# Will this change to a Trainium2 kernel pass its check?

The kernel runs 3 model parts in a row (gpt2xl, stablelm, starcoder3) on the 8 cores of one Trainium2 chip. It is written with Tile and Bass and kept as a source tree under src/, which a build step joins into one file. The check builds it, runs it in the instruction-level simulator with the race detector on, and compares the outputs with a reference. The source before the change passes.

## The change

~~~diff
--- /dev/null
+++ b/src/memory.py
@@ -0,0 +1,34 @@
+from src.common.arena import Arena, Region, dtype_bytes
+from src.common.context import BF16
+from src.gpt2xl import plan as first
+from src.stablelm import plan as second
+from src.starcoder3 import plan as third
+PHASES = ["ln1", "qkv", "attn", "ob", "dn", "mlpB", "l2n", "l2a", "l2b", "l3a", "l3b", "l3c"]
+ALL = "ln1", "l3c"
+RINGS = {
+    "acc": [(0, 1), (1, 1)], "acc3": [(0, 1), (1, 1), (7, 1)], "pair": [(0, 2)],
+    "tr": [(2, 1)], "turns": [(2, 1), (1, 1)], "mix": [(3, 1)],
+    "wide": [(4, 2), (6, 2)], "half": [(4, 1), (6, 1)], "quad": [(4, 1), (5, 1), (6, 1), (7, 1)], "odd": [(5, 1), (7, 1)], "triple": [(4, 3)],
+}
+FIRST, MIDDLE = first.BOXES, first.MIDDLE_BOXES
+SECOND = second.BOXES | third.EARLY_BOXES
+THIRD = first.LATE_BOXES | third.BOXES
+COMMON = [
+    Region("ones", 256, *ALL), Region("ident", 256, *ALL), Region("causal", 256, "ln1", "attn"),
+    Region("stack16", 32, *ALL), Region("stack8", 32, *ALL), Region("gates", 4, *ALL, 6),
+    *(Region(f"vec{i}", 256, *ALL) for i in range(4)), *(Region(f"vec{i}_rows", 128, "ln1", "qkv") for i in range(4)),
+    *(Region("ln_" + n, b, "ln1", "mlpB", 4) for n, b in (("stats", 128), ("mv", 16), ("bits", 8), ("var", 8), ("sums", 12))),
+]
+def regions():
+    boxes = [Region("box_" + n, box_bytes(s, *t), a, b) for n, (s, a, b, *t) in (FIRST | MIDDLE | SECOND | THIRD).items()]
+    return COMMON + first.REGIONS + second.REGIONS + third.REGIONS + boxes
+def arena(tc, stack):
+    return Arena(tc, stack, regions(), PHASES, RINGS)
+def tiles(cx, boxes):
+    return {n: cx.arena.tile("box_" + n, s, *(t or [BF16])) for n, (s, _, _, *t) in boxes.items()}
+def box_bytes(shape, dtype=BF16):
+    size = dtype_bytes(dtype)
+    for n in shape[1:]:
+        size *= n
+    return size
+
--- a/src/schedule.py
+++ b/src/schedule.py
@@ -1,71 +1,39 @@
 from contextlib import ExitStack
 from types import SimpleNamespace
-from src.common.arena import Arena, Region, dtype_bytes
+from src import memory
 from src.common.consts import Consts, Vectors
 from src.common.context import BF16, Context
 from src.common.exchange import Exchange
 from src.common.pipeline import Pipeline
 from src.common.stream import Stream, gate
-from src.common.weave import by_hand, chain, part, run as run_stages, steps, weave
+from src.common.weave import by_hand, chain, part, run as run_all, steps, weave
 from src.gpt2xl import attention, head24, ln1, ln2, mlp_down, mlp_up, oproj, plan, qkv
 from src.gpt2xl.config import D, STEPS
+from src.memory import tiles
 from src.stablelm import down as down2, gate_up, norm as norm2, output as output2, plan as plan2
 from src.stablelm.config import D as D2
 from src.starcoder3 import cache, mix, norm as norm3, oproj as oproj3, plan as plan3, qkv as qkv3, scores
-PHASES = ["ln1", "qkv", "attn", "ob", "dn", "mlpB", "l2n", "l2a", "l2b", "l3a", "l3b", "l3c"]
-RINGS = {"acc": [(0, 1), (1, 1)], "acc3": [(0, 1), (1, 1), (7, 1)], "tr": [(2, 1)], "turns": [(2, 1), (1, 1)], "mix": [(3, 1)], "wide": [(4, 2), (6, 2)], "half": [(4, 1), (6, 1)],
-         "quad": [(4, 1), (5, 1), (6, 1), (7, 1)], "odd": [(5, 1), (7, 1)], "triple": [(4, 3)], "pair": [(0, 2)]}
-BOXES2 = plan2.BOXES | plan3.EARLY_BOXES
-BOXES3 = plan.LATE_BOXES | plan3.BOXES
-ALL_BOXES = plan.BOXES | plan.MIDDLE_BOXES | BOXES2 | BOXES3
-COMMON = [
-    Region("ones", 256, "ln1", "l3c"), Region("ident", 256, "ln1", "l3c"), Region("causal", 256, "ln1", "attn"),
-    Region("stack16", 32, "ln1", "l3c"), Region("stack8", 32, "ln1", "l3c"), *(Region(f"vec{i}", 256, "ln1", "l3c") for i in range(4)), *(Region(f"vec{i}_rows", 128, "ln1", "qkv") for i in range(4)),
-    Region("gates", 4, "ln1", "l3c", 6), *(Region("ln_" + n, b, "ln1", "mlpB", 4) for n, b in (("stats", 128), ("mv", 16), ("bits", 8), ("var", 8), ("sums", 12))),
-]
 def run(tc, ins, outs):
     cx = Context(tc, ins, outs)
     cx.core, cx.parts, cx.gates = tc.nc.partition_id(), 0, 0
     with ExitStack() as stack:
-        boxes = [Region("box_" + n, shape_bytes(s, *t), a, b) for n, (s, a, b, *t) in ALL_BOXES.items()]
-        cx.arena = Arena(tc, stack, COMMON + plan.REGIONS + plan2.REGIONS + plan3.REGIONS + boxes, PHASES, RINGS)
-        cx.stream, cx.pipeline = Stream(cx), Pipeline(cx)
-        layers(cx)
-def layers(cx):
-    nc = cx.nc
-    st, st2, st3 = SimpleNamespace(x={}, w3=[], x2={}, hid={}, sums={}, mix={}, rows={}), SimpleNamespace(wgu=[], parts=[]), SimpleNamespace()
-    vectors = start_loads(cx, st)
-    with by_hand(cx):
-        first_half(cx, st, st2, st3, vectors)
-        gathered = nc.dram_tensor("y0_gathered", [4, 128, D], BF16)
-        gathered1 = nc.dram_tensor("y1_gathered", [2, 128, D2], BF16)
-        cx.ex.open(tiles(cx, plan.MIDDLE_BOXES), plan.MIDDLE_PUSHES)
-        st.y0 = {j: cx.ex.boxes[f"y0_{j}"] if j < 2 else gathered[j - 2] for j in range(6)}
-        st.y0T = cx.arena.tile("y0T", [128, 13, 96], BF16)
-        norm = ln2.chunk(cx, st, "B")
-        steps(norm, 1)
-        weave(mlp_up.chunk(cx, st, "A", (2, 2, 2)), (norm, 2))
-        plan3.key_loads(cx, st3)
-        cache.start(cx, st3)
-        keys = cache.run(cx, st3)
-        run_stages(mlp_down.tiles(cx, st, "A", (0, 1)), mlp_up.local(cx, st, "B"))
-        steps(keys, 3)
-        up, finish = mlp_up.chunk(cx, st, "B", (2, 1, 3)), mlp_down.finish(cx, st, "A", (0, 1))
-        weave(up, finish)
-        run_stages(keys)
-        cx.ex.open(tiles(cx, BOXES2), plan2.PUSHES + plan3.EARLY_PUSHES)
-        norm = norm2.run(cx, st2, st.y0)
-        steps(norm, 1)
-        plan2.down_loads(cx, st2, after=gate(cx))
-        plan3.query_loads(cx, st3)
-        plan3.key_value_loads(cx, st3)
-        run_stages(norm, gate_up.run(cx, st2))
-        qkv3.rotation(cx, st3)
-        run_stages(down2.run(cx, st2, ("spec16", "spec8")))
-        down2.scatter(cx, st2)
-        cx.ex.open(tiles(cx, BOXES3) | {"y0_rest": gathered[:], "y1_gathered": gathered1[:]}, plan.LATE_PUSHES + plan2.LATE_PUSHES + plan3.PUSHES)
-        third_layer(cx, st, st2, st3)
-    cx.ex.close()
+        cx.arena = memory.arena(tc, stack)
+        cx.stream, cx.pipeline, cx.ex = Stream(cx), Pipeline(cx), Exchange(cx)
+        st, st2, st3 = SimpleNamespace(x={}, w3=[], x2={}, hid={}, sums={}, mix={}, rows={}), SimpleNamespace(wgu=[], parts=[]), SimpleNamespace()
+        cx.ex.open(tiles(cx, memory.FIRST), plan.PUSHES)
+        vectors = start_loads(cx, st)
+        gathered = [tc.nc.dram_tensor(n, shape, BF16) for n, shape in (("y0_gathered", [4, 128, D]), ("y1_gathered", [2, 128, D2]))]
+        with by_hand(cx):
+            first_half(cx, st, st2, st3, vectors)
+            cx.ex.open(tiles(cx, memory.MIDDLE), plan.MIDDLE_PUSHES)
+            st.y0 = {j: cx.ex.boxes[f"y0_{j}"] if j < 2 else gathered[0][j - 2] for j in range(6)}
+            second_half(cx, st, st3)
+            cx.ex.open(tiles(cx, memory.SECOND), plan2.PUSHES + plan3.EARLY_PUSHES)
+            second_layer(cx, st, st2, st3)
+            boxes = tiles(cx, memory.THIRD) | {"y0_rest": gathered[0][:], "y1_gathered": gathered[1][:]}
+            cx.ex.open(boxes, plan.LATE_PUSHES + plan2.LATE_PUSHES + plan3.PUSHES)
+            third_layer(cx, st, st2, st3)
+        cx.ex.close()
 def start_loads(cx, st):
     cx.vec = Vectors()
     vectors = [cx.vec.load(cx, "vec0", plan.early_vectors(cx))]
@@ -82,8 +50,6 @@
     plan.o_loads(cx, st)
     plan.up_loads(cx, st)
     ln1.start(cx, st)
-    cx.ex = Exchange(cx)
-    cx.ex.open(tiles(cx, plan.BOXES), plan.PUSHES)
     qkv.start(cx, st)
     oproj.start(cx, st)
     head24.start(cx, st)
@@ -93,9 +59,9 @@
     statistics = ln1.statistics(cx, st)
     steps(statistics, 1)
     cx.vec.turn(cx, vectors[0])
-    run_stages(ln1.normalize(cx, st, a))
+    run_all(ln1.normalize(cx, st, a))
     steps(statistics, 1)
-    run_stages(ln1.columns(cx, st, a, "quad"), statistics)
+    run_all(ln1.columns(cx, st, a, "quad"), statistics)
     qkv.third_head(cx, st)
     vectors += [cx.vec.load(cx, f"vec{i + 1}", v(cx)) for i, v in enumerate((plan.late_vectors, plan2.vectors, plan3.vectors))]
     weave(qkv.chunk(cx, st, a), ln1.normalize(cx, st, ("own",)))
@@ -116,29 +82,44 @@
     norm, project = ln2.chunk(cx, st, "A"), oproj.chunk(cx, st, "B")
     steps(norm, 4)
     steps(project, 1)
-    run_stages(norm, project, mlp_up.local(cx, st, "A"))
+    run_all(norm, project, mlp_up.local(cx, st, "A"))
     plan2.gate_up_loads(cx, st2, (2, 3), after=gate(cx))
+def second_half(cx, st, st3):
+    norm = ln2.chunk(cx, st, "B")
+    steps(norm, 1)
+    weave(mlp_up.chunk(cx, st, "A", (2, 2, 2)), (norm, 2))
+    plan3.key_loads(cx, st3)
+    cache.start(cx, st3)
+    keys = cache.run(cx, st3)
+    st.y0T = cx.arena.tile("y0T", [128, 13, 96], BF16)
+    run_all(mlp_down.tiles(cx, st, "A", (0, 1)), mlp_up.local(cx, st, "B"))
+    steps(keys, 3)
+    weave(mlp_up.chunk(cx, st, "B", (2, 1, 3)), mlp_down.finish(cx, st, "A", (0, 1)))
+    run_all(keys)
+def second_layer(cx, st, st2, st3):
+    norm = norm2.run(cx, st2, st.y0)
+    steps(norm, 1)
+    plan2.down_loads(cx, st2, after=gate(cx))
+    plan3.query_loads(cx, st3)
+    plan3.key_value_loads(cx, st3)
+    run_all(norm, gate_up.run(cx, st2))
+    qkv3.rotation(cx, st3)
+    run_all(down2.run(cx, st2, ("spec16", "spec8")))
+    down2.scatter(cx, st2)
 def third_layer(cx, st, st2, st3):
     tile = lambda j, ring="acc": mlp_down.tiles(cx, st, "B", (j,), ring)
-    run_stages(tile(2))
+    run_all(tile(2))
     norm = norm3.run(cx, st3, st.y0[0])
     steps(norm, 1)
     plan3.value_loads(cx, st3, after=gate(cx))
     plan3.o_loads(cx, st3)
     output = output2.run(cx, st2, st.rows["A"])
     weave((norm, 3), part(output, 2))
-    run_stages(norm3.residual(cx, st3), qkv3.run(cx, st3), output, tile(3))
+    run_all(norm3.residual(cx, st3), qkv3.run(cx, st3), output, tile(3))
     weave((chain(scores.queries(cx, st3), scores.new_keys(cx, st3), scores.run(cx, st3)), 3), tile(4, "acc3"))
-    run_stages(tile(5), mlp_down.finish(cx, st, "B", (2, 3)))
+    run_all(tile(5), mlp_down.finish(cx, st, "B", (2, 3)))
     finish = mlp_down.finish(cx, st, "B", (4, 5))
     weave((mix.run(cx, st3), 4), part(finish, 1))
-    run_stages(finish)
-    run_stages(mix.columns(cx, st3), oproj3.run(cx, st3))
-def tiles(cx, boxes):
-    return {n: cx.arena.tile("box_" + n, s, *(t or [BF16])) for n, (s, _, _, *t) in boxes.items()}
-def shape_bytes(shape, dtype=BF16):
-    size = dtype_bytes(dtype)
-    for n in shape[1:]:
-        size *= n
-    return size
+    run_all(finish)
+    run_all(mix.columns(cx, st3), oproj3.run(cx, st3))
 
~~~

## Review

The diff moves the creation of Exchange and the first cx.ex.open ahead of start_loads, moves the y0T tile after cache.run, and reorders the regions. This read of src/schedule.py is to show: which calls stood before Exchange in the old order?

~~~text
$ cat -n src/schedule.py | sed -n '66,125p'
66	        cx.ex.open(tiles(cx, BOXES3) | {"y0_rest": gathered[:], "y1_gathered": gathered1[:]}, plan.LATE_PUSHES + plan2.LATE_PUSHES + plan3.PUSHES)
67	        third_layer(cx, st, st2, st3)
68	    cx.ex.close()
69	def start_loads(cx, st):
70	    cx.vec = Vectors()
71	    vectors = [cx.vec.load(cx, "vec0", plan.early_vectors(cx))]
72	    plan.qkv_load(cx, st, 0, "sync")
73	    ln1.load(cx, st, (0, 1), ("scalar",))
74	    cx.consts = Consts(cx)
75	    ln1.load(cx, st, ("own",))
76	    plan.qkv_load(cx, st, 1, "scalar")
77	    plan.small_loads(cx, st)
78	    plan.qkv_load(cx, st, 2, "sync")
79	    ln1.load(cx, st, (2, 3), ("scalar",))
80	    ln1.load(cx, st, (4, 5))
81	    plan.last_head_loads(cx, st)
82	    plan.o_loads(cx, st)
83	    plan.up_loads(cx, st)
84	    ln1.start(cx, st)
85	    cx.ex = Exchange(cx)
86	    cx.ex.open(tiles(cx, plan.BOXES), plan.PUSHES)
87	    qkv.start(cx, st)
88	    oproj.start(cx, st)
89	    head24.start(cx, st)
90	    return vectors
91	def first_half(cx, st, st2, st3, vectors):
92	    a, b, c = STEPS
93	    statistics = ln1.statistics(cx, st)
94	    steps(statistics, 1)
95	    cx.vec.turn(cx, vectors[0])
96	    run_stages(ln1.normalize(cx, st, a))
97	    steps(statistics, 1)
98	    run_stages(ln1.columns(cx, st, a, "quad"), statistics)
99	    qkv.third_head(cx, st)
100	    vectors += [cx.vec.load(cx, f"vec{i + 1}", v(cx)) for i, v in enumerate((plan.late_vectors, plan2.vectors, plan3.vectors))]
101	    weave(qkv.chunk(cx, st, a), ln1.normalize(cx, st, ("own",)))
102	    attend = attention.tiles(cx, st, a)
103	    weave(ln1.columns(cx, st, "own", "odd"), part(attend, 2))
104	    weave(chain(ln1.normalize(cx, st, b), ln1.columns(cx, st, b, "odd")), part(attend, 3))
105	    second = chain(ln1.normalize(cx, st, c), ln1.columns(cx, st, c, "odd"))
106	    weave(qkv.chunk(cx, st, b), (attend, 2), (second, 2))
107	    last = chain(head24.project(cx, st), ln1.residual(cx, st))
108	    weave(qkv.chunk(cx, st, c), (attention.tiles(cx, st, b), 2), last)
109	    plan.down_loads(cx, st)
110	    plan2.gate_up_loads(cx, st2, (0, 1))
111	    for v in vectors[1:]:
112	        cx.vec.turn(cx, v)
113	    ln2.start(cx, st)
114	    mlp_up.start(cx, st)
115	    weave(attention.tiles(cx, st, c, "turns"), chain(head24.attend(cx, st), oproj.chunk(cx, st, "A")))
116	    norm, project = ln2.chunk(cx, st, "A"), oproj.chunk(cx, st, "B")
117	    steps(norm, 4)
118	    steps(project, 1)
119	    run_stages(norm, project, mlp_up.local(cx, st, "A"))
120	    plan2.gate_up_loads(cx, st2, (2, 3), after=gate(cx))
121	def third_layer(cx, st, st2, st3):
122	    tile = lambda j, ring="acc": mlp_down.tiles(cx, st, "B", (j,), ring)
123	    run_stages(tile(2))
124	    norm = norm3.run(cx, st3, st.y0[0])
125	    steps(norm, 1)
~~~

Lines 70 to 86 of src/schedule.py show that the vector, weight and x loads, Consts and ln1.start stood before Exchange and open. The read of src/common/exchange.py is to show: what do the constructor and open of Exchange emit?

~~~text
$ cat -n src/common/exchange.py | sed -n '1,80p'
1	from src.common.context import CORES
2	class Exchange:
3	    def __init__(self, cx):
4	        self.cx, self.boxes, self.opened, self.used = cx, {}, None, 0
5	    def open(self, boxes, pushes):
6	        self.close()
7	        self.boxes.update(boxes)
8	        self.opened = self.cx.tc.collective(replica_groups=[list(range(CORES))], shared_outs=list(boxes.values()), sems=pushes)
9	        self.cc, self.used = self.opened.__enter__(), 0
10	    def close(self):
11	        if self.opened:
12	            self.opened.__exit__(None, None, None)
13	    def push(self, dst, src, pattern, mode, **sizes):
14	        sem = self.cc.sems[self.used]
15	        self.used += 1
16	        inc = self.cc.remote_dma_broadcast_einops(dst, src, remote_sem=sem, sizes=sizes or None, **{mode: pattern})
17	        self.cc.wait_inc(sem, inc, acquire=[dst])
18	    def scatter_rows(self, dst, src):
19	        self.push(dst, src, "R (S a) c -> S (R a) c", "rearrange", S=CORES, a=src.shape[0] // CORES)
20	    def scatter_side(self, dst, src):
21	        self.push(dst, src, "R (S a) c -> S a R c", "rearrange", S=CORES, a=src.shape[0] // CORES)
22	    def gather_rows(self, dst, src):
23	        self.push(dst, src, "R a c -> S (R a) c", "repeat")
24	    def gather_side(self, dst, src):
25	        self.push(dst, src, "R a c -> S a R c", "repeat")
~~~

The diff also changes the Arena call and the order in which tiles are made. This read of src/common/arena.py is to show: how are offsets given to regions?

~~~text
$ cat -n src/common/arena.py | sed -n '1,80p'
1	import random
2	from dataclasses import dataclass
3	PARTITION_BYTES = 212_480
4	BANK_BYTES = 2048
5	@dataclass(frozen=True)
6	class Region:
7	    name: str
8	    bytes: int
9	    first: str
10	    last: str
11	    slots: int = 1
12	    @property
13	    def span(self):
14	        return -(-self.bytes // 32) * 32 * self.slots
15	def place(regions, live, rank):
16	    placed, offsets, top = [], {}, 0
17	    for r in sorted(regions, key=rank):
18	        a, b = live[r.name]
19	        at = 0
20	        for lo, hi, first, last in placed:
21	            if first <= b and a <= last and lo < at + r.span:
22	                at = max(at, hi)
23	        offsets[r.name] = at
24	        top = max(top, at + r.span)
25	        placed.append((at, at + r.span, a, b))
26	        placed.sort()
27	    return offsets, top
28	def fit(regions, phases, tries=400):
29	    live = {r.name: (phases.index(r.first), phases.index(r.last)) for r in regions}
30	    best = None
31	    for seed in range(tries):
32	        shake = random.Random(seed)
33	        weight = {r.name: r.span * (1 + (seed > 0) * shake.uniform(-0.6, 0.6)) for r in regions}
34	        offsets, top = place(regions, live, lambda r: (-weight[r.name], r.name))
35	        if best is None or top < best[1]:
36	            best = offsets, top
37	        if top <= PARTITION_BYTES:
38	            return best
39	    raise AssertionError(f"SBUF plan needs {best[1]} bytes per partition")
40	class Arena:
41	    def __init__(self, tc, stack, regions, phases, rings):
42	        self.regions = {r.name: r for r in regions}
43	        self.offsets, self.top = fit(regions, phases)
44	        self.sbuf = stack.enter_context(tc.sbuf_pool(name="arena", bufs=1))
45	        self.psum = stack.enter_context(tc.psum_pool(name="banks", bufs=1))
46	        self.rings, self.turn, self.made = rings, dict.fromkeys(rings, 0), 0
47	    def tile(self, name, shape, dtype, slot=0, at=0):
48	        r = self.regions[name]
49	        size = dtype_bytes(dtype)
50	        for n in shape[1:]:
51	            size *= n
52	        assert at + size <= r.bytes and slot < r.slots, (name, shape, at + size, r.bytes)
53	        self.made += 1
54	        where = self.offsets[name] + slot * (r.span // r.slots) + at
55	        return self.sbuf.tile(list(shape), dtype, offset=where, name=f"{name}_{self.made}", tag=f"{name}_{self.made}")
56	    def bank(self, ring, shape, dtype):
57	        runs = self.rings[ring]
58	        first, count = runs[self.turn[ring] % len(runs)]
59	        self.turn[ring] += 1
60	        size = dtype_bytes(dtype)
61	        for n in shape[1:]:
62	            size *= n
63	        assert size <= count * BANK_BYTES, (ring, shape)
64	        self.made += 1
65	        return self.psum.tile(list(shape), dtype, offset=first * BANK_BYTES, name=f"{ring}_{self.made}", tag=f"{ring}_{self.made}")
66	def dtype_bytes(dtype):
67	    return 4 if "32" in str(dtype) else 2
~~~

Exchange.__init__ lines 3-4 emit nothing; open lines 5-9 enters a collective over the boxes. In src/common/arena.py, place lines 15-27 separates overlapping phase windows, while fit line 33 draws its shake in list order, which the diff alters. Which windows do the first boxes and y0T have, and who reads y0T?

~~~text
$ grep -rnE 'y0T|BOXES *=|"(ln1|qkv|attn|ob|dn|mlpB)", *"' src
src/starcoder3/plan.py:11:    Region("kn", BLOCKS * 128 * 2, "ob", "mlpB", 6), Region("kT3", PAIRS * KEYS * 2, "ob", "l3b"), Region("v3", BLOCKS * 128 * 2, "l3a", "l3c", PAIRS),
src/starcoder3/plan.py:20:EARLY_BOXES = {"spec16": ([128, Y1], "l2n", "l3a"), "spec8": ([64, Y1], "l2n", "l3a")}
src/starcoder3/plan.py:21:BOXES = {"q3": ([24, OWN_COLS], "l3a", "l3b"), "kv3": ([1, 3, 2, 8, 32], "l3a", "l3c"), "m3": ([24, 8, OWN_COLS], "l3a", "l3c"),
src/schedule.py:15:PHASES = ["ln1", "qkv", "attn", "ob", "dn", "mlpB", "l2n", "l2a", "l2b", "l3a", "l3b", "l3c"]
src/schedule.py:20:ALL_BOXES = plan.BOXES | plan.MIDDLE_BOXES | BOXES2 | BOXES3
src/schedule.py:22:    Region("ones", 256, "ln1", "l3c"), Region("ident", 256, "ln1", "l3c"), Region("causal", 256, "ln1", "attn"),
src/schedule.py:23:    Region("stack16", 32, "ln1", "l3c"), Region("stack8", 32, "ln1", "l3c"), *(Region(f"vec{i}", 256, "ln1", "l3c") for i in range(4)), *(Region(f"vec{i}_rows", 128, "ln1", "qkv") for i in range(4)),
src/schedule.py:24:    Region("gates", 4, "ln1", "l3c", 6), *(Region("ln_" + n, b, "ln1", "mlpB", 4) for n, b in (("stats", 128), ("mv", 16), ("bits", 8), ("var", 8), ("sums", 12))),
src/schedule.py:44:        st.y0T = cx.arena.tile("y0T", [128, 13, 96], BF16)
src/gpt2xl/plan.py:6:LN2_PHASES = {"A": ("attn", "attn"), "B": ("ob", "ob")}
src/gpt2xl/plan.py:8:    Region("x", 3200, "ln1", "qkv", 5), Region("n", 3200, "ln1", "qkv", 3), Region("xo", 3200, "ln1", "qkv"), Region("no", 3200, "ln1", "qkv"),
src/gpt2xl/plan.py:9:    Region("hT", 19968, "ln1", "qkv"), Region("hTo", 2496, "ln1", "qkv"), Region("xbT", 4992, "ln1", "attn"),
src/gpt2xl/plan.py:10:    Region("w3", 4992, "ln1", "qkv", 3), Region("w2", 3328, "ln1", "qkv"), Region("w24", 4992, "ln1", "qkv"), Region("wo", 41600, "ln1", "attn"),
src/gpt2xl/plan.py:11:    Region("wup", 19968, "ln1", "mlpB"), Region("wupL", 6656, "ln1", "dn"),
src/gpt2xl/plan.py:12:    Region("wdn", 19200, "attn", "l3c"), Region("wdnL", 6400, "attn", "l3c"),
src/gpt2xl/plan.py:13:    Region("qk", 1536, "ln1", "attn", 5), Region("v", 2304, "ln1", "attn"),
src/gpt2xl/plan.py:14:    Region("p", 1536, "qkv", "attn", 3), Region("pt", 1536, "qkv", "attn", 2), Region("mixr", 384, "qkv", "attn", 2),
src/gpt2xl/plan.py:15:    Region("small", 32, "ln1", "l3c", 9),
src/gpt2xl/plan.py:16:    Region("p24", 1536, "attn", "attn"), Region("pt24", 1536, "attn", "attn"),
src/gpt2xl/plan.py:17:    Region("kvr", 256, "qkv", "attn"), Region("q24", 192, "ln1", "attn"), Region("k24", 1536, "ln1", "attn"),
src/gpt2xl/plan.py:18:    Region("mask24", 1536, "qkv", "attn"), Region("keys24", 3072, "ln1", "qkv"), Region("tok24", 4, "ln1", "qkv"),
src/gpt2xl/plan.py:19:    Region("mixT", 2496, "ln1", "attn"), Region("h2o", 2496, "attn", "dn"),
src/gpt2xl/plan.py:20:    Region("hidA", 3072, "ob", "dn"), Region("hidB", 6144, "mlpB", "l3c"), Region("hidL", 384, "attn", "l3c"),
src/gpt2xl/plan.py:21:    Region("part", 4096, "dn", "l3c", 3), Region("xd", 4992, "attn", "l3c"),
src/gpt2xl/plan.py:22:    Region("y0T", 2496, "dn", "l3c"), Region("y0r", 3200, "dn", "l3c"), Region("y0rB", 3200, "l3b", "l3c", 2),
src/gpt2xl/plan.py:23:    Region("bv", 384, "ln1", "qkv"), Region("bkv", 256, "ln1", "qkv"),
src/gpt2xl/plan.py:24:    Region("ln2A_x", 4 * 13 * 32, "attn", "attn"), Region("ln2B_x", 4 * 13 * 64, "attn", "ob"),
src/gpt2xl/plan.py:28:BOXES = {"stats1": ([128, 6, 2], "ln1", "qkv", F32), "kv24": ([96, 8, 128], "ln1", "attn"), "mix": ([128, 8, QKV], "ln1", "attn"), "h2A": ([128, 8, 13, 32], "ln1", "ob")}
src/gpt2xl/plan.py:29:MIDDLE_BOXES = {"stats2": ([128, 2, 2], "ob", "l2n", F32), "h2B": ([128, 8, 13, 64], "ob", "mlpB"), **{f"part{j}": ([128, D], "ob", "mlpB") for j in (0, 1)},
src/gpt2xl/plan.py:30:                "y0_0": ([128, D], "ob", "l3a"), "y0_1": ([128, D], "ob", "l2n")}
src/gpt2xl/plan.py:31:LATE_BOXES = {f"part{j}": ([128, D], "l3a", "l3c") for j in range(2, 6)}
src/gpt2xl/mlp_down.py:22:    split_rows(lambda a, b, c: nc.vector.tensor_tensor(a, b, c, ALU.add), st.y0T[:, :, own], y, st.xd[:, :, own])
src/gpt2xl/mlp_down.py:25:    down.columns_to_rows(cx, rows, st.y0T[:, :, own], KT)
src/stablelm/plan.py:8:    Region("wgu", 16 * WIDTH * 2, "attn", "l2a"), Region("wdn2", 6 * D * 2, "l2n", "l2b"),
src/stablelm/plan.py:13:BOXES = {"d2_0": ([128, D], "l2n", "l3c"), "d2_1": ([128, D], "l2n", "l3c")}
~~~

The first boxes come from plan.BOXES, imported by the diff as src.gpt2xl.plan. This read is to show: which shapes, windows and loads does src/gpt2xl/plan.py give to the regions and boxes?

~~~text
$ cat -n src/gpt2xl/plan.py | sed -n '1,75p'
1	import numpy as np
2	from src.common.arena import Region
3	from src.common.context import BF16, F32
4	from src.common.stream import Weights
5	from src.gpt2xl.config import CHUNKS, D, FF_LOCAL, FF_OWN, LAST_HEAD, QKV, own_span, span
6	LN2_PHASES = {"A": ("attn", "attn"), "B": ("ob", "ob")}
7	REGIONS = [
8	    Region("x", 3200, "ln1", "qkv", 5), Region("n", 3200, "ln1", "qkv", 3), Region("xo", 3200, "ln1", "qkv"), Region("no", 3200, "ln1", "qkv"),
9	    Region("hT", 19968, "ln1", "qkv"), Region("hTo", 2496, "ln1", "qkv"), Region("xbT", 4992, "ln1", "attn"),
10	    Region("w3", 4992, "ln1", "qkv", 3), Region("w2", 3328, "ln1", "qkv"), Region("w24", 4992, "ln1", "qkv"), Region("wo", 41600, "ln1", "attn"),
11	    Region("wup", 19968, "ln1", "mlpB"), Region("wupL", 6656, "ln1", "dn"),
12	    Region("wdn", 19200, "attn", "l3c"), Region("wdnL", 6400, "attn", "l3c"),
13	    Region("qk", 1536, "ln1", "attn", 5), Region("v", 2304, "ln1", "attn"),
14	    Region("p", 1536, "qkv", "attn", 3), Region("pt", 1536, "qkv", "attn", 2), Region("mixr", 384, "qkv", "attn", 2),
15	    Region("small", 32, "ln1", "l3c", 9),
16	    Region("p24", 1536, "attn", "attn"), Region("pt24", 1536, "attn", "attn"),
17	    Region("kvr", 256, "qkv", "attn"), Region("q24", 192, "ln1", "attn"), Region("k24", 1536, "ln1", "attn"),
18	    Region("mask24", 1536, "qkv", "attn"), Region("keys24", 3072, "ln1", "qkv"), Region("tok24", 4, "ln1", "qkv"),
19	    Region("mixT", 2496, "ln1", "attn"), Region("h2o", 2496, "attn", "dn"),
20	    Region("hidA", 3072, "ob", "dn"), Region("hidB", 6144, "mlpB", "l3c"), Region("hidL", 384, "attn", "l3c"),
21	    Region("part", 4096, "dn", "l3c", 3), Region("xd", 4992, "attn", "l3c"),
22	    Region("y0T", 2496, "dn", "l3c"), Region("y0r", 3200, "dn", "l3c"), Region("y0rB", 3200, "l3b", "l3c", 2),
23	    Region("bv", 384, "ln1", "qkv"), Region("bkv", 256, "ln1", "qkv"),
24	    Region("ln2A_x", 4 * 13 * 32, "attn", "attn"), Region("ln2B_x", 4 * 13 * 64, "attn", "ob"),
25	    *(Region("ln2" + c + s, n * own_span(c)[1] * 13, *LN2_PHASES[c]) for c in CHUNKS for s, n in (("_t", 4), ("_sq", 2))),
26	    *(Region("ln2" + c + s, 4 * own_span(c)[1], *LN2_PHASES[c]) for c in CHUNKS for s in ("_mean", "_rstd", "_bits")),
27	]
28	BOXES = {"stats1": ([128, 6, 2], "ln1", "qkv", F32), "kv24": ([96, 8, 128], "ln1", "attn"), "mix": ([128, 8, QKV], "ln1", "attn"), "h2A": ([128, 8, 13, 32], "ln1", "ob")}
29	MIDDLE_BOXES = {"stats2": ([128, 2, 2], "ob", "l2n", F32), "h2B": ([128, 8, 13, 64], "ob", "mlpB"), **{f"part{j}": ([128, D], "ob", "mlpB") for j in (0, 1)},
30	                "y0_0": ([128, D], "ob", "l3a"), "y0_1": ([128, D], "ob", "l2n")}
31	LATE_BOXES = {f"part{j}": ([128, D], "l3a", "l3c") for j in range(2, 6)}
32	PUSHES, MIDDLE_PUSHES, LATE_PUSHES = 1 + 1 + 6 + 1, 1 + 2 + 2 + 1, 8
33	def early_vectors(cx):
34	    v = {k[7:]: a for k, a in cx.ins.items() if k.startswith("gpt2xl_")}
35	    q, k = v["b_q"], v["b_k"]
36	    return [("g_a", [(0, 0, v["g_a"])]), ("b_a", [(0, 0, v["b_a"])]), ("q01", [(0, 0, q[cx.own(0, QKV, 128)])]), ("k01", [(0, 0, k[cx.own(0, QKV, 128)])]),
37	            ("q2", [(0, 0, q[cx.own(128, QKV, 64)]), (1, 0, k[cx.own(128, QKV, 64)])]), ("q24", [(0, 0, q[LAST_HEAD:])]), ("b_o", [(0, 0, v["b_o"])])]
38	def late_vectors(cx):
39	    v = {k[7:]: a for k, a in cx.ins.items() if k.startswith("gpt2xl_")}
40	    return [*((n, [(0, 0, v[n])]) for n in ("g_m", "b_m", "b_down")), ("b_up", [(0, 0, v["b_up"][cx.own(0, FF_OWN, FF_OWN)])]),
41	            ("b_upL", [(0, 0, v["b_up"][8 * FF_OWN :])])]
42	def small_loads(cx, st):
43	    ins, load = cx.ins, cx.nc.gpsimd.dma_start
44	    st.bv = cx.arena.tile("bv", [128, QKV], BF16)
45	    load(st.bv, ins["gpt2xl_b_v"][cx.own(0, QKV, QKV)].partition_broadcast(128))
46	    st.bkv = cx.arena.tile("bkv", [96, 2, 64], BF16)
47	    for i, n in enumerate(("b_k", "b_v")):
48	        load(st.bkv[:, i], ins["gpt2xl_" + n][LAST_HEAD:].partition_broadcast(96))
49	    numbers = np.array([[128 * j + 16 * c + a for j in range(6) for a in range(16)] for c in range(8)], np.float32)
50	    table = cx.nc.inline_tensor(numbers, "own_tokens")
51	    st.tok24 = cx.arena.tile("tok24", [96, 1], F32)
52	    load(st.tok24, table[cx.own(0, 1, 1), :].rearrange("o p -> p o"))
53	def qkv_load(cx, st, i, queue):
54	    source = cx.ins["gpt2xl_" + ("w_q", "w_k", "w_v")[i]][:, cx.own(0, QKV, QKV)]
55	    st.w3.append(Weights(cx, "w3", [QKV], [((), source)], D, slot=i, queues=(queue,)))
56	def last_head_loads(cx, st):
57	    names, ins = ("w_q", "w_k", "w_v"), cx.ins
58	    st.w24 = Weights(cx, "w24", [3, 64], [((i,), ins["gpt2xl_" + n][:, LAST_HEAD:]) for i, n in enumerate(names)], D)
59	def o_loads(cx, st):
60	    st.wo = Weights(cx, "wo", [D], [((), cx.ins["gpt2xl_w_o"])], D, (3, 6, 9))
61	def up_loads(cx, st):
62	    up = cx.ins["gpt2xl_w_up"]
63	    st.wup = Weights(cx, "wup", [FF_OWN], [((), up[:, cx.own(0, FF_OWN, FF_OWN)])], D, (6,))
64	    st.wupL = Weights(cx, "wupL", [FF_LOCAL], [((), up[:, 8 * FF_OWN :])], D)
65	def down_loads(cx, st):
66	    down = cx.ins["gpt2xl_w_down"]
67	    st.wdn = Weights(cx, "wdn", [D], [((), down[cx.own(0, FF_OWN, FF_OWN), :])], FF_OWN, (3,))
68	    st.wdnL = Weights(cx, "wdnL", [D], [((), down[8 * FF_OWN :, :])], FF_LOCAL)
~~~

y0T spans dn to l3c (src/gpt2xl/plan.py:22) and is used at mlp_down.py:22 and 25; it is now made before finish, so no reader precedes it. The first boxes start at ln1, as the loads do, hence cannot share their bytes. Where does lib define the collective that open enters?

~~~text
$ grep -rnE 'def (collective|remote_dma_broadcast_einops|wait_inc|__enter__|__exit__|dram_tensor)|class .*[Cc]ollective|shared_outs' lib/concourse
(library or docs, not printed)
~~~

The diff keeps part of the work under by_hand and some calls before it, from src.common.weave. This read is to show: what does by_hand set, and do weave, steps and run finish each stage in the order they are given?

~~~text
$ cat -n src/common/weave.py | sed -n '1,60p'
1	from concourse import mybir
2	ORDERED = {mybir.EngineType.PE, mybir.EngineType.Activation, mybir.EngineType.DVE}
3	def by_hand(cx):
4	    return cx.tc.manual_schedule(engines=ORDERED)
5	def chain(*stages):
6	    for s in stages:
7	        yield from s
8	def pause(n):
9	    for _ in range(n):
10	        yield
11	def part(stage, n):
12	    for _ in range(n):
13	        yield next(stage)
14	def steps(stage, n):
15	    for _ in range(n):
16	        next(stage)
17	def run(*stages):
18	    for s in stages:
19	        for _ in s:
20	            pass
21	def weave(*stages):
22	    live = [s if isinstance(s, tuple) else (s, 1) for s in stages]
23	    while live:
24	        for s in list(live):
25	            for _ in range(s[1]):
26	                if next(s[0], live) is live:
27	                    live.remove(s)
28	                    break
~~~

The diff builds Stream before Exchange and uses gate(cx) from src.common.stream. This read is to show: which queues and gate tiles do the loads use?

~~~text
$ cat -n src/common/stream.py | sed -n '1,70p'
1	from src.common.context import BF16, F32
2	RING = 24
3	RUN = 400
4	class Stream:
5	    def __init__(self, cx):
6	        self.cx, self.loads = cx, 0
7	        self.ring = [cx.tc.alloc_semaphore(f"stream{i}") for i in range(RING)]
8	    def load(self, tile, pieces, queues=("sync",), after=None, run=None):
9	        sem = self.ring[self.loads % RING]
10	        self.loads += 1
11	        if run:
12	            pieces = [p for piece in pieces for p in short_runs(*piece, run)]
13	        touched = [tile] if after is None else [tile, after]
14	        with self.cx.tc.tile_critical(name=f"load{self.loads}", done={(sem, 16 * len(pieces)): touched}):
15	            if after is not None:
16	                self.cx.nc.sync.keepalive_nop([self.cx.nc.sync.lower_ap(after)])
17	            for i, (dst, src) in enumerate(pieces):
18	                getattr(self.cx.nc, queues[i % len(queues)]).dma_start(dst, src).then_inc(sem, 16)
19	def gate(cx):
20	    cx.gates += 1
21	    mark = cx.arena.tile("gates", [1, 1], F32, cx.gates)
22	    cx.nc.vector.memset(mark, 0.0)
23	    return mark
24	def short_runs(dst, src, run):
25	    n = src.shape[-1]
26	    if n <= run:
27	        return [(dst, src)]
28	    step = -(-n // -(-n // run))
29	    index = (slice(None),) * (len(src.shape) - 1)
30	    return [(dst[(*index, slice(c, min(n, c + step)))], src[(*index, slice(c, min(n, c + step)))]) for c in range(0, n, step)]
31	def tiled(dst, src, n):
32	    full = n // 128
33	    pieces = [(dst[:, :full], src[: 128 * full].rearrange("(k p) c -> p k c", p=128))] if full else []
34	    return pieces + ([(dst[: n % 128, full], src[128 * full : n])] if n % 128 else [])
35	class Weights:
36	    def __init__(self, cx, region, shape, sources, rows, cuts=(), pad=True, after=None, slot=0, queues=("sync",), run=RUN):
37	        self.parts, self.tiles, kt = [], [], -(-rows // 128)
38	        bounds = [0, *cuts, kt]
39	        size = 2
40	        for n in shape:
41	            size *= n
42	        for lo, hi in zip(bounds, bounds[1:]):
43	            t = cx.arena.tile(region, [128, hi - lo, *shape], BF16, slot, lo * size)
44	            if pad and hi == kt and rows % 128:
45	                cx.nc.gpsimd.memset(t[rows % 128 :, hi - lo - 1], 0.0)
46	            pieces = []
47	            for index, src in sources:
48	                pieces += tiled(t[(slice(None), slice(None), *index)], src[128 * lo : min(rows, 128 * hi)], min(rows, 128 * hi) - 128 * lo)
49	            cx.stream.load(t, pieces, queues, after, run)
50	            self.tiles.append(t)
51	            self.parts += [t[:, k] for k in range(hi - lo)]
52	    def __getitem__(self, k):
53	        return self.parts[k]
~~~

run finishes its stages in the given order, steps only advances one stage, and weave takes turns among its stages; manual_schedule covers PE, Activation and DVE; loads keep their order and their ring. The result named lib/concourse/kernels/custom_comms/integration.py:7088 and quad_alltoall.py:736 for a collective and its context. Where is the Tile collective, with its entry rules, described?

~~~text
$ grep -rnE 'tc\.collective|entry handshake|shared_outs|entry barrier|core_barrier|def collective' docs
(library or docs, not printed)
~~~

The same entry should have code or a stub in lib, since wait_inc and shared_outs are used by src/common/exchange.py. Which lines of lib define collective on the Tile context?

~~~text
$ grep -rnE 'class TileCollectiveContext|def collective\(|CollectiveContext:|entry.*shared_out|shared_outs.*entry|shared_outs:' lib/concourse
(library or docs, not printed)
~~~

The definition of collective on the Tile context begins at lib/concourse/tile.py:2266. What does the entry start, and where is it waited for?

~~~text
$ cat -n lib/concourse/tile.py | sed -n '2276,2355p'
(library or docs, not printed)
~~~

The diff puts open before the loads and moves y0T behind the cache. Which lines of src use cx.ex, its boxes, tile_critical or the own semaphores, and is any of them issued in start_loads?

~~~text
$ grep -rnE 'cx\.ex\.|\.boxes\[|tile_critical|alloc_semaphore|cx\.gates|"(y0r|part|kT3|kn|cos|rot)"' src
src/starcoder3/mix.py:20:            v_new = cx.ex.boxes["kv3"][:, i // 2, 1, 4 * (i % 2) : 4 * (i % 2) + 4, :].rearrange("u r c -> u (r c)")
src/starcoder3/mix.py:30:    cx.ex.gather_side(cx.ex.boxes["m3"], rows)
src/starcoder3/mix.py:33:    box = cx.ex.boxes["m3"]
src/starcoder3/norm.py:9:    boxes = [(cx.ex.boxes["spec16"], 0), (cx.ex.boxes["spec8"], 16)]
src/starcoder3/plan.py:11:    Region("kn", BLOCKS * 128 * 2, "ob", "mlpB", 6), Region("kT3", PAIRS * KEYS * 2, "ob", "l3b"), Region("v3", BLOCKS * 128 * 2, "l3a", "l3c", PAIRS),
src/starcoder3/plan.py:12:    Region("rot", 256, "l2b", "l3b"), Region("sgn", 4, "l2b", "l3a"), Region("bo3", OWN_COLS * 2, "l3a", "l3b"),
src/starcoder3/plan.py:27:            *((n, [(0, 0, v[n][0]), (1, 0, v[n][0])]) for n in ("cos", "sin"))]
src/starcoder3/plan.py:37:    st.kn = [cx.arena.tile("kn", [128, BLOCKS, HEAD], BF16, i) for i in range(PAIRS)]
src/starcoder3/cache.py:5:    st.kT = cx.arena.tile("kT3", [128, PAIRS, KEYS], BF16)
src/starcoder3/scores.py:7:        mm.transpose(cx, turned[:, h], cx.ex.boxes["q3"][:, HEAD * h : HEAD * h + HEAD])
src/starcoder3/scores.py:15:    kv, one = cx.ex.boxes["kv3"], cx.consts.ones[0:1, 0:1]
src/starcoder3/qkv.py:9:    st.rot = cx.arena.tile("rot", [128, 128], BF16)
src/starcoder3/qkv.py:10:    nc.vector.tensor_scalar_mul(st.rot, ident, cx.vec("cos"))
src/starcoder3/qkv.py:30:    cx.ex.scatter_rows(cx.ex.boxes["q3"], rows[:, :OWN_COLS])
src/starcoder3/qkv.py:31:    cx.ex.push(cx.ex.boxes["kv3"], rows[:, OWN_COLS:], "R (S t u) (i c) -> S u t i R c", "rearrange", S=8, t=3, u=1, i=2, c=32)
src/starcoder3/oproj.py:19:    box = cx.ex.boxes["y2"]
src/starcoder3/oproj.py:20:    cx.ex.gather_side(box, y)
src/schedule.py:28:    cx.core, cx.parts, cx.gates = tc.nc.partition_id(), 0, 0
src/schedule.py:42:        cx.ex.open(tiles(cx, plan.MIDDLE_BOXES), plan.MIDDLE_PUSHES)
src/schedule.py:43:        st.y0 = {j: cx.ex.boxes[f"y0_{j}"] if j < 2 else gathered[j - 2] for j in range(6)}
src/schedule.py:56:        cx.ex.open(tiles(cx, BOXES2), plan2.PUSHES + plan3.EARLY_PUSHES)
src/schedule.py:66:        cx.ex.open(tiles(cx, BOXES3) | {"y0_rest": gathered[:], "y1_gathered": gathered1[:]}, plan.LATE_PUSHES + plan2.LATE_PUSHES + plan3.PUSHES)
src/schedule.py:68:    cx.ex.close()
src/schedule.py:86:    cx.ex.open(tiles(cx, plan.BOXES), plan.PUSHES)
src/common/down.py:6:    return cx.arena.tile("part", [128, width], BF16, cx.parts % 3)
src/common/stream.py:7:        self.ring = [cx.tc.alloc_semaphore(f"stream{i}") for i in range(RING)]
src/common/stream.py:14:        with self.cx.tc.tile_critical(name=f"load{self.loads}", done={(sem, 16 * len(pieces)): touched}):
src/common/stream.py:20:    cx.gates += 1
src/common/stream.py:21:    mark = cx.arena.tile("gates", [1, 1], F32, cx.gates)
src/common/pipeline.py:12:        self.filled = cx.tc.alloc_semaphore("filled")
src/common/pipeline.py:13:        self.emptied = {e: cx.tc.alloc_semaphore("emptied_" + e) for e in ("scalar", "vector")}
src/common/pipeline.py:21:        with cx.tc.tile_critical(name="pipeline", done=done):
src/common/norms.py:31:    cx.ex.push(box, mv, "R (j a) c -> S (R a) j c", "repeat", j=mv.shape[0] // 16, a=16)
src/gpt2xl/ln2.py:17:    cx.ex.gather_side(cx.ex.boxes["h2" + name].rearrange("p r k c -> p r (k c)"), st.h2o[:, 13 * o : 13 * (o + n)])
src/gpt2xl/head24.py:20:    cx.ex.gather_side(cx.ex.boxes["kv24"], rows.rearrange("p i c -> p (i c)"))
src/gpt2xl/head24.py:28:    nc, ident, kv = cx.nc, cx.consts.ident, cx.ex.boxes["kv24"]
src/gpt2xl/plan.py:21:    Region("part", 4096, "dn", "l3c", 3), Region("xd", 4992, "attn", "l3c"),
src/gpt2xl/plan.py:22:    Region("y0T", 2496, "dn", "l3c"), Region("y0r", 3200, "dn", "l3c"), Region("y0rB", 3200, "l3b", "l3c", 2),
src/gpt2xl/attention.py:37:        box = cx.ex.boxes["mix"][mix_place(u.j) : mix_place(u.j) + OWN]
src/gpt2xl/attention.py:38:        cx.ex.scatter_side(box, out.rearrange("p h e -> p (h e)"))
(54 lines in all)
~~~

lib/concourse/tile.py:2337-2355 says that opening a collective starts its barrier, and that in each basic block the wait for this barrier comes ahead of the collective's first operation. The grep put no cx.ex use in lines 70-84, though its print stopped at 40 of 54 lines. Does the changed kernel pass the check?

## Verdict

1. The change opens the first collective before start_loads, makes the DRAM tensors earlier, makes y0T after cache.start, and moves gates ahead of vec in COMMON.
2. Byte sharing: before and now, plan.BOXES (src/gpt2xl/plan.py:28) live from ln1, and place (src/common/arena.py:15-27) gives disjoint bytes to overlapping windows. Regions that begin at ln1 therefore cannot meet these boxes, whichever is made first. Closed.
3. Early entry: by lib/concourse/tile.py:2337-2355 opening starts the barrier, and in each basic block the wait for it comes ahead of the collective's first operation. One collective is open at a time, since Exchange.open closes the former. Every core opens in the same order; a dependency of the entry on a load was not seen. The engine and its queue were not read: open, weighed low.
4. y0T: its uses are mlp_down.py:22 and 25, in finish, which is made after the tile; its window is dn to l3c. The later creation puts it behind the ln2 B tiles. Closed.
5. Semaphores: the loads keep their order, so src/common/stream.py:9 gives the same ring entries, and the push counts are unchanged. Closed.
6. The risk that weighs most: fit (arena.py:33) draws random weights in list order, so offsets may move and an unseen wrong window, or a failed fit, may appear. The windows are unchanged and up to 400 seeds may be tried, so this likely comes out clean, but it stays open.

Forecast: passes.

## The check

~~~text
tile_stack_gpt2xl_stablelm_starcoder3.py: 39 modules, 1420 lines
Relative error of output 0 in the simulator: 3.836e-03
Relative error of output 1 in the simulator: 5.455e-03
Relative error of output 2 in the simulator: 6.042e-03
1 passed
~~~

## What the pass rests on

The change passed, with relative errors of 3.836e-03, 5.455e-03 and 6.042e-03. The choice that carries most weight is the ln1 start of the box windows in src/gpt2xl/plan.py:28, as the boxes are now made before the loads. Does the check fail once h2A alone has its window begun at ob?

The ln1 start of the window of h2A (src/gpt2xl/plan.py:28) keeps its 6656 bytes apart from regions that end at qkv or attn, such as wo or hT. With ob as its start, place may put it in their bytes, although the box tile is made first. The load of the later tile would then wait for the release of h2A, whose data come from attention, the output projection and ln2, which need that load. Tile's scheduler should find this cycle at the build.

~~~diff
--- a/src/gpt2xl/plan.py
+++ b/src/gpt2xl/plan.py
@@ -25,7 +25,7 @@
     *(Region("ln2" + c + s, n * own_span(c)[1] * 13, *LN2_PHASES[c]) for c in CHUNKS for s, n in (("_t", 4), ("_sq", 2))),
     *(Region("ln2" + c + s, 4 * own_span(c)[1], *LN2_PHASES[c]) for c in CHUNKS for s in ("_mean", "_rstd", "_bits")),
 ]
-BOXES = {"stats1": ([128, 6, 2], "ln1", "qkv", F32), "kv24": ([96, 8, 128], "ln1", "attn"), "mix": ([128, 8, QKV], "ln1", "attn"), "h2A": ([128, 8, 13, 32], "ln1", "ob")}
+BOXES = {"stats1": ([128, 6, 2], "ln1", "qkv", F32), "kv24": ([96, 8, 128], "ln1", "attn"), "mix": ([128, 8, QKV], "ln1", "attn"), "h2A": ([128, 8, 13, 32], "ob", "ob")}
 MIDDLE_BOXES = {"stats2": ([128, 2, 2], "ob", "l2n", F32), "h2B": ([128, 8, 13, 64], "ob", "mlpB"), **{f"part{j}": ([128, D], "ob", "mlpB") for j in (0, 1)},
                 "y0_0": ([128, D], "ob", "l3a"), "y0_1": ([128, D], "ob", "l2n")}
 LATE_BOXES = {f"part{j}": ([128, D], "l3a", "l3c") for j in range(2, 6)}
~~~

Likely a deadlock at the build: Tile's scheduler should report a tile made after h2A in the same bytes that waits for a slot which h2A does not release. The simulator should not start.

~~~text
tile_stack_gpt2xl_stablelm_starcoder3.py: 39 modules, 1420 lines
E   concourse.bass_interp.DeadlockException: Deadlock detected!
E   Tile kn_281_2006 (needed by I-4070, InstRemoteWaitInc from src/common/stream.py:14) is waiting for a slot of tag 'kn_281' (without tag= or offset=, a tile's tag is its name) of pool 'arena' (bufs=1); live tiles on the bytes of that tag's free slots: wo_26_224.
E   Tile kn_282_2007 (needed by I-4075, InstRemoteWaitInc from src/common/stream.py:14) is waiting for a slot of tag 'kn_282' (without tag= or offset=, a tile's tag is its name) of pool 'arena' (bufs=1); live tiles on the bytes of that tag's free slots: wo_26_224.
E   Tile kn_283_2008 (needed by I-4080, InstRemoteWaitInc from src/common/stream.py:14) is waiting for a slot of tag 'kn_283' (without tag= or offset=, a tile's tag is its name) of pool 'arena' (bufs=1); live tiles on the bytes of that tag's free slots: wo_26_224, wo_27_232.
E   Tile kn_284_2009 (needed by I-4085, InstRemoteWaitInc from src/common/stream.py:14) is waiting for a slot of tag 'kn_284' (without tag= or offset=, a tile's tag is its name) of pool 'arena' (bufs=1); live tiles on the bytes of that tag's free slots: wo_27_232.
E   Tile kn_285_2010 (needed by I-4090, InstRemoteWaitInc from src/common/stream.py:14) is waiting for a slot of tag 'kn_285' (without tag= or offset=, a tile's tag is its name) of pool 'arena' (bufs=1); live tiles on the bytes of that tag's free slots: wo_27_232.
E   Tile wo_28_240 (needed by I-241, InstMemset from src/common/stream.py:45) is waiting for a slot of tag 'wo_28' (without tag= or offset=, a tile's tag is its name) of pool 'arena' (bufs=1); live tiles on the bytes of that tag's free slots: box_h2A_4_110.
E   Tile wkv3_324_2494 (needed by I-4169, InstRemoteWaitInc from src/common/stream.py:14) is waiting for a slot of tag 'wkv3_324' (without tag= or offset=, a tile's tag is its name) of pool 'arena' (bufs=1); live tiles on the bytes of that tag's free slots: wup_30_259.
E   If tiles on the same bytes must be live at the same time, give one of them other bytes, for example with offset= or a larger ring window.
Core 0 deadlocked waiting for tile slot kn_281_2006 (space=SB, bytes=360448, tag=Some("kn_281_arena_102")) in I-4070
Core 0 deadlocked waiting for tile slot kn_282_2007 (space=SB, bytes=360448, tag=Some("kn_282_arena_102")) in I-4075
Core 0 deadlocked waiting for tile slot kn_283_2008 (space=SB, bytes=360448, tag=Some("kn_283_arena_102")) in I-4080
Core 0 deadlocked waiting for tile slot kn_284_2009 (space=SB, bytes=360448, tag=Some("kn_284_arena_102")) in I-4085
Core 0 deadlocked waiting for tile slot kn_285_2010 (space=SB, bytes=360448, tag=Some("kn_285_arena_102")) in I-4090
Core 0 deadlocked waiting for tile slot wo_28_240 (space=SB, bytes=1638400, tag=Some("wo_28_arena_102")) in I-241
Core 0 deadlocked waiting for tile slot wkv3_324_2494 (space=SB, bytes=393216, tag=Some("wkv3_324_arena_102")) in I-4169
(cores stuck: [0]; every core's waits and its program are in check.log)
1 failed
~~~

## Why

The changed kernel makes the first boxes before start_loads. In src/gpt2xl/plan.py:28 all four have windows that begin at ln1, so place in src/common/arena.py:15-27 keeps them apart from wo, whose window is ln1 to attn. The try that began the window of h2A at ob bears this out for h2A: Tile's scheduler refused the build, with wo_28 waiting for bytes held by box_h2A_4, made before it. That try does not isolate the other three boxes, the later making of y0T or the new order in COMMON, and it was not applied to the source before the change. In these runs the kernel passed while the window of h2A began at ln1, and the build deadlocked when it began at ob with h2A still made before wo.

Read before the verdict: src/schedule.py:66-125, src/common/exchange.py:1-80, src/common/arena.py:1-80, src/gpt2xl/plan.py:1-75, src/common/weave.py:1-60, src/common/stream.py:1-70, lib/concourse/tile.py:2276-2355.
